# Will this change to a Trainium2 kernel pass its check?

The kernel runs 3 model parts in a row (qformer, siglip, santa) on the 8 cores of one Trainium2 chip. It is written with Tile and Bass and kept as a source tree under src/, which a build step joins into one file. The check builds it, runs it in the instruction-level simulator with the race detector on, and compares the outputs with a reference. The source before the change passes.

## The change

~~~diff
--- a/src/common/arena.py
+++ b/src/common/arena.py
@@ -2,7 +2,7 @@
 BF16, F32 = mybir.dt.bfloat16, mybir.dt.float32
 ZONES = {
     "const": 5120,
-    "vec": 23552,
+    "vec": 26624,
     "act": 21760,
     "a0": 22528,
     "a1": 22528,
--- a/src/common/matmul.py
+++ b/src/common/matmul.py
@@ -15,6 +15,13 @@
         rows = slice(base, base + in_.shape[0])
         ins = s.kit.pe.transpose(out, in_, s.kit.consts.eye[rows, rows])
     return s.mark("pe", ins)
+def columns(s, bank, pieces, out):
+    kit = s.kit
+    for col, first, row in pieces:
+        spot = kit.f32(bank)[first : first + row.shape[1], col : col + 1]
+        ins = kit.pe.matmul(spot, row, kit.consts.ones[:, 0:1], start=True, stop=True)
+    made = s.mark("pe", ins)
+    return copy(s, "dve", out[:, :], kit.f32(bank)[:, : out.shape[1]], [made])
 def add_col(s, engine, out, in_, col, after=(), scale=None):
     if engine == "act":
         return s.op("act", after, s.kit.act.activation, out, in_, ACT.Identity, bias=col)
--- a/src/common/order.py
+++ b/src/common/order.py
@@ -1,7 +1,7 @@
 from contextlib import contextmanager
 ENGINES = ("pe", "act", "dve", "pool")
-RING = 4
-VECTORS = 5
+RING = 8
+VECTORS = 4
 class Lines:
     def __init__(self, tc):
         names = [*ENGINES, *(f"load{k}" for k in range(RING)), *(f"vec{k}" for k in range(VECTORS))]
--- a/src/qformer/close.py
+++ b/src/qformer/close.py
@@ -53,7 +53,7 @@
         flipped = flips(s, [(spots[t], plan.xn[:, 3 * i + t :: K]) for t in range(3)], ready)
         for t in range(3):
             k = slice(3 * i + t, 3 * i + t + 1)
-            gain, bias = columns[:, 0, k], columns[:, 1, k]
+            gain, bias = columns[:, k], columns[:, slice(K + k.start, K + k.stop)]
             marks.append(affine_col(s, engine, out[:, 3 * i + t, :], spots[t], gain, bias, [flipped]))
     return marks
 
--- a/src/qformer/cross.py
+++ b/src/qformer/cross.py
@@ -8,8 +8,8 @@
     s.wait("pe", *normed)
     for at, cols in ((out[:, 0:128], A), (out[LOW, 128:256], B)):
         done = chain(s, at, [(plan.w_cq[:, t, cols], plan.x1T[:, t, :]) for t in range(c.TILES)])
-    a = add_col(s, "dve", plan.cq_a[:, :], out[:, 0:128], plan.b_cq[:, 0:1], [done], scale=c.SCALE)
-    return a, add_col(s, "dve", plan.cq_b[:, :], out[LOW, 128:256], plan.b_cq[LOW, 1:2], scale=c.SCALE)
+    a = add_col(s, "dve", plan.cq_a[:, :], out[:, 0:128], plan.cols_cross[:, 0:1], [done], scale=c.SCALE)
+    return a, add_col(s, "dve", plan.cq_b[:, :], out[LOW, 128:256], plan.cols_cross[LOW, 1:2], scale=c.SCALE)
 def head(plan, h):
     if h < 2:
         at = slice(h * 64, (h + 1) * 64)
--- a/src/qformer/layer.py
+++ b/src/qformer/layer.py
@@ -1,14 +1,16 @@
 from src.common.exchange import gather, scatter
 from src.common.matmul import preload, warm
 from src.common.order import section
-from src.qformer import close, cross, fold, mlp, selfattn, source
+from src.qformer import close, cross, fold, mlp, scalars, selfattn, source
 from src.siglip import config as after
 ROWS = "R p n -> S p R n"
 FIRST = (6, 1)
 def self_attention(kit, plan, wires):
     consts = kit.consts
     with section(kit, "self_attention") as s:
-        warm(s, 9, 7)
+        warm(s, 7, 7)
+        scalars.self_attention(s, plan, 6)
+        warm(s, 2, 7)
         turned = selfattn.turn(s, plan)
         scores, v_0, v_1 = selfattn.project(s, plan, turned)
         evacs = [source.turn(s, plan, 0, 2, "act")]
@@ -33,20 +35,24 @@
         s.banks([mixed[1]], 1)
         s.keep([marks[2]], plan.xs, plan.x, plan.xqT, plan.xsT, plan.w_q, plan.w_k, plan.w_v)
         s.keep([marks[2]], plan.q_a, plan.q_b, plan.k_a, plan.k_b)
-        s.keep([marks[2]], plan.v, plan.p, plan.pT, plan.b_q, plan.b_k, plan.b_v)
-        s.rest(plan.mem, plan.memT, *plan.soft.tensors, consts.eye, consts.zeros)
+        s.keep([marks[2]], plan.v, plan.p, plan.pT)
+        s.rest(plan.mem, plan.memT, plan.cols_self, *plan.soft.tensors, consts.eye, consts.zeros, consts.ones)
     wires.post("mix1", [gather(plan.all1[:, :, :], plan.mix1[:, :], ROWS)])
 def source_keys(kit, plan, wires, stream):
     with section(kit, "source_keys") as s:
         started = close.residual(s, FIRST, plan.b_o, plan.x)
+        biased = scalars.source(s, plan, 3)
         a = source.keys(s, plan, 2)
-        s.op("pool", (), kit.pool.tensor_copy, plan.norm_a[:, :, :], plan.norm_a16[:, :, :])
         gate = s.gate(a)
+        normed = scalars.first_norm(s, plan, 7)
         s.keep([a], plan.ck_a)
         s.banks([a], 2)
-        s.keep([started], plan.x, plan.b_o, kit.consts.eye, kit.consts.ones)
+        s.banks([biased], 3)
+        s.banks([normed], 7)
+        s.keep([started], plan.x, plan.b_o, kit.consts.eye)
+        s.keep([normed], kit.consts.ones)
         s.banks([started], *FIRST)
-        s.rest(plan.memT, plan.w_ck, plan.b_ck, plan.norm_a, plan.norm_a16)
+        s.rest(plan.memT, plan.w_ck, plan.cols_source)
     stream.batch("vec1", gate)
     wires.swap("keys a", source.swap(plan, "keys a"))
 def first_close(kit, plan, wires, stream):
@@ -59,8 +65,11 @@
         projected = close.project(s, plan, FIRST, plan.mixT, plan.w_o)
         gate = s.gate(projected[1])
         evac = []
-        fill = lambda: evac.append(source.third_head(s, plan, 4, paired))
-        normed = close.norm(s, plan, FIRST, (0, 3), projected, plan.x1T, plan.norm_a, fill)
+        def fill():
+            evac.append(source.third_head(s, plan, 4, paired))
+            evac.append(scalars.cross(s, plan, 7))
+        normed = close.norm(s, plan, FIRST, (0, 3), projected, plan.x1T, plan.cols_a, fill)
+        s.banks(evac[1:], 7)
         out = evac[0]()
         s.keep(out[:1], plan.ck_b)
         s.keep(out[1:], plan.v_2)
@@ -69,8 +78,8 @@
         s.banks([normed[2]], 0)
         s.banks([normed[5]], 3)
         s.banks([normed[2], normed[5]], *FIRST)
-        s.rest(plan.mixT, plan.xn, plan.w_o, plan.w_ck, plan.w_cv, plan.w_2, plan.memT, plan.b_ck)
-        s.rest(plan.norm_a, *plan.stats.tensors, kit.consts.eye, kit.consts.power)
+        s.rest(plan.mixT, plan.xn, plan.w_o, plan.w_ck, plan.w_cv, plan.w_2, plan.memT, plan.cols_source)
+        s.rest(plan.cols_a, *plan.stats.tensors, kit.consts.eye, kit.consts.power, kit.consts.ones)
     stream.batch("vec2", gate)
     wires.swap("keys b", source.swap(plan, "keys b"))
 SCORES = (4, 5, 6, 7, 0, 1)
@@ -94,12 +103,11 @@
         s.keep([asked[1]], plan.cq_a, plan.cq_b)
         s.keep(exps, plan.cp, plan.soft.sm)
         s.keep([exps[1], tops[1]], plan.soft.nb)
-        s.rest(plan.x1T, plan.w_cq, plan.b_cq, plan.ck_a, plan.v_2, plan.w_cv, plan.memT, kit.consts.eye)
+        s.rest(plan.x1T, plan.w_cq, plan.cols_cross, plan.ck_a, plan.v_2, plan.w_cv, plan.memT, kit.consts.eye)
     wires.swap("values", source.swap(plan, "values"))
     return exps
 def cross_attention(kit, plan, wires, stream):
     with section(kit, "cross_attention") as s:
-        s.op("pool", (), kit.pool.tensor_copy, plan.norm_c[:, :, :], plan.norm_c16[:, :, :])
         scored = cross.scores(s, plan, SCORES, (2,), ())
         gate = s.gate(scored[1])
         exps = [cross.exponentials(s, plan, 1, SCORES, ())]
@@ -113,7 +121,7 @@
         third = cross.turn(s, plan, 2, 4, cross.spread(s, plan, 2, exps[1]))
         turned.append(third("dve"))
         marks.append(cross.mix(s, plan, CROSS_MIX, 2, turned[2]))
-        mixed = selfattn.finish_mix(s, CROSS_MIX, marks, plan.b_cv, plan.mix2)
+        mixed = selfattn.finish_mix(s, CROSS_MIX, marks, plan.cols_cross[:, 2:4], plan.mix2)
         preload(s, kit.ACT.Gelu_apprx_tanh)
         s.keep(mixed, plan.mix2)
         s.banks([mixed[0]], 5)
@@ -124,7 +132,7 @@
         s.banks([turned[2]], 4)
         s.keep([scored[1]], plan.cq_b, plan.ck_b)
         s.keep([marks[2]], plan.cv, plan.cpT)
-        s.rest(plan.cp, plan.b_cv, plan.norm_c, plan.norm_c16)
+        s.rest(plan.cp, plan.cols_cross)
         s.rest(*plan.soft.tensors, kit.consts.eye, kit.consts.zeros, kit.consts.spill)
     stream.batch("w_up", gate)
     wires.post("mix2", [gather(plan.all2[:, :, :], plan.mix2[:, :], ROWS)])
@@ -134,6 +142,7 @@
         close.residual_turned(s, rows, plan.b_co, plan.x1T)
         pack.turn(s, 2)
         mlp.start(s, plan, sums)
+        s.wait("pe", scalars.second_norm(s, plan, 3))
         warmed = warm(s, 7, 3)
         picked = close.pick(s, plan, plan.all2)
         gate = s.gate(picked[0])
@@ -145,7 +154,7 @@
         projected = close.project(s, plan, rows, plan.mixT, plan.w_co)
         gate = s.gate(projected[1])
         s.keep(projected, plan.w_co)
-        normed = close.norm(s, plan, rows, (2, 3), projected, plan.x2T, plan.norm_c, lambda: warm(s, 10, 5))
+        normed = close.norm(s, plan, rows, (2, 3), projected, plan.x2T, plan.cols_c, lambda: warm(s, 10, 5))
         hid = [mlp.up(s, plan, pack, 0, banks[0], normed), mlp.up(s, plan, pack, 1, banks[1])]
         mlp.residual(s, plan, sums)
         for m in range(2, 6):
@@ -160,7 +169,7 @@
         s.banks([out[1]], 7)
         s.banks([hid[5]], 5, 6, 0, 1, 3)
         s.rest(plan.x2T, plan.mixT, plan.xn, plan.w_up, plan.w_down, plan.hid)
-        s.rest(pack.cols, plan.norm_c, *plan.stats.tensors, consts.eye, consts.power, consts.eye4, consts.zeros, consts.spill)
+        s.rest(pack.cols, plan.cols_c, *plan.stats.tensors, consts.eye, consts.power, consts.eye4, consts.zeros, consts.spill)
         s.banks([hid[5]], 2)
     stream.batch("w_o a of siglip", gate)
     wires.post("parts", [scatter(plan.parts[:, :], plan.part[:, :], "R (S r) n -> S (R r) n")])
--- a/src/qformer/loads.py
+++ b/src/qformer/loads.py
@@ -1,38 +1,28 @@
-from src.common.stream import by_blocks, by_rows, column, row
+from src.common.stream import by_blocks, by_rows, row
 from src.qformer import config as c
 def early_vectors(kit, plan):
     ins = kit.ins
-    heads = lambda name, low=(0, 64): head_columns(getattr(plan, name), ins["qformer_" + name], low)
-    b_o = row(plan.b_o, ins["qformer_b_o"])
-    return [*heads("b_k", (0,)), *heads("b_q", (0,))], heads("b_v"), [*heads("b_ck"), b_o, *columns(ins, plan.norm_a16, "a")]
+    rows = lambda *names: [row(getattr(plan, name), ins["qformer_" + name]) for name in names]
+    return rows("b_k", "b_q", "b_v"), rows("b_o", "b_ck", "g_a", "b_a")
 def source(kit, plan):
     ins = kit.ins
     load = lambda order, name: order(name, getattr(plan, name), ins["qformer_" + name])
-    mem = ins["qformer_mem"]
     yield "x", plan.xs, [(plan.xs[:, :, :], ins["qformer_x"].rearrange("(i p) n -> p i n", p=128))]
     yield from (load(by_blocks, name) for name in ("w_k", "w_q", "w_v"))
-    yield "mem", plan.mem, [(plan.mem[:, i, :], mem[i * 128 : (i + 1) * 128, :]) for i in range(4)]
+    yield load(by_blocks, "mem")
     yield load(by_blocks, "w_ck")
     yield "w_o", plan.w_o, mix_rows(plan.w_o, ins["qformer_w_o"])
     yield load(by_blocks, "w_cv")
     yield load(by_blocks, "w_cq")
-    cols = [part for name in ("b_cq", "b_cv") for part in head_columns(getattr(plan, name), ins["qformer_" + name])]
-    yield "vec1", None, cols
+    yield "vec1", None, [row(getattr(plan, name), ins["qformer_" + name]) for name in ("b_cq", "b_cv")]
     yield "w_co", plan.w_co, mix_rows(plan.w_co, ins["qformer_w_co"])
     yield load(by_blocks, "w_up")
     yield load(by_rows, "w_down")
 def late_vectors(kit, plan, pack):
     ins = kit.ins
     yield from pack.load_flat("b_up", ins["qformer_b_up"])
-    for name in ("b_co", "b_down", "g_m", "b_m"):
+    for name in ("b_co", "b_down", "g_m", "b_m", "g_c", "b_c"):
         yield row(getattr(plan, name), ins["qformer_" + name])
-    yield from columns(ins, plan.norm_c16, "c")
-def head_columns(tensor, src, low=(0, 64)):
-    third = [(tensor, tensor[h : h + 64, 1:2], src[128:192].unsqueeze(1)) for h in low]
-    return [(tensor, tensor[:, 0:1], src[0:128].unsqueeze(1)), *third]
-def columns(ins, tensor, name):
-    for i, kind in enumerate("gb"):
-        yield column(tensor, tensor[:, i, :], ins[f"qformer_{kind}_{name}"])
 def mix_rows(dst, src):
     grouped = src.rearrange("(g j) n -> j g n", j=c.COLS)
     pairs = src.rearrange("(j h r) n -> h r j n", h=2, r=c.COLS)
--- a/src/qformer/plan.py
+++ b/src/qformer/plan.py
@@ -91,15 +91,14 @@
         }
     def vectors(self, kit):
         row = lambda n: ([1, n], BF16)
-        items = dict.fromkeys(("b_q", "b_k", "b_v", "b_cq", "b_ck", "b_cv"), ([128, 2], BF16))
-        items |= {name: row(c.DIM) for name in ("b_o", "b_co", "b_down")}
-        items |= dict.fromkeys(("norm_a16", "norm_c16"), ([128, 2, c.TILES], BF16))
-        items |= dict.fromkeys(("norm_a", "norm_c"), ([128, 2, c.TILES], F32))
+        items = {name: row(c.COLS) for name in ("b_q", "b_k", "b_v", "b_cq", "b_ck", "b_cv")}
+        items |= {name: row(c.DIM) for name in ("b_o", "b_co", "b_down", "g_a", "b_a", "g_c", "b_c")}
+        items |= {f"cols_{name}": ([128, n], F32) for name, n in (("self", 6), ("source", 2), ("a", 12), ("cross", 4), ("c", 12))}
         items |= dict.fromkeys(("g_m", "b_m"), ([32, c.DIM], BF16))
         at = 0
         for name, tensor in kit.line_up("vec", items, at).items():
             setattr(self, name, tensor)
-        at = 6 * 32 + 3 * 2 * c.DIM + 2 * 32 + 2 * 64 + 2 * 2 * c.DIM
+        at = 6 * 384 + 7 * 2 * c.DIM + 3 * 32 + 2 * 64 + 2 * 2 * c.DIM
         self.soft = Soft(kit, "qs", "vec", at, 128, 12)
         self.stats = Stats(kit, "qn", "vec", at + Soft.size(12), 128, 3)
         self.end = at + Soft.size(12) + Stats.size(3)
--- /dev/null
+++ b/src/qformer/scalars.py
@@ -0,0 +1,31 @@
+from src.common.matmul import columns
+from src.qformer import config as c
+def heads(*rows):
+    pieces = []
+    for i, row in enumerate(rows):
+        third = row[:, 128:192]
+        pieces += [(2 * i, 0, row[:, 0:128]), (2 * i + 1, 0, third), (2 * i + 1, 64, third)]
+    return pieces
+def norm(gain, bias):
+    return [(i * c.TILES + k, 0, row[:, k :: c.TILES]) for i, row in enumerate((gain, bias)) for k in range(c.TILES)]
+def self_attention(s, plan, bank):
+    done = columns(s, bank, heads(plan.b_q, plan.b_k, plan.b_v), plan.cols_self)
+    s.keep([done], plan.b_q, plan.b_k, plan.b_v)
+    return done
+def source(s, plan, bank):
+    done = columns(s, bank, heads(plan.b_ck), plan.cols_source)
+    s.keep([done], plan.b_ck)
+    return done
+def first_norm(s, plan, bank):
+    done = columns(s, bank, norm(plan.g_a, plan.b_a), plan.cols_a)
+    s.keep([done], plan.g_a, plan.b_a, plan.cols_a)
+    return done
+def cross(s, plan, bank):
+    done = columns(s, bank, heads(plan.b_cq, plan.b_cv), plan.cols_cross)
+    s.keep([done], plan.b_cq, plan.b_cv, plan.cols_cross)
+    return done
+def second_norm(s, plan, bank):
+    done = columns(s, bank, norm(plan.g_c, plan.b_c), plan.cols_c)
+    s.keep([done], plan.g_c, plan.b_c, plan.cols_c)
+    return done
+
--- a/src/qformer/selfattn.py
+++ b/src/qformer/selfattn.py
@@ -28,10 +28,10 @@
     xq, _ = pick(s, plan, turned)
     columns(q[:, 0:128], plan.w_q, A, plan.xqT, after=[xq])
     q_done = columns(q[LOW, 128:256], plan.w_q, B, plan.xqT)
-    k_a_out = add_col(s, "act", plan.k_a[:, :], k_a, plan.b_k[:, 0:1], [k_a_done])
-    k_b_out = add_col(s, "act", plan.k_b[:, :], k_b, plan.b_k[LOW, 1:2], [k_b_done])
-    add_col(s, "dve", plan.q_a[:, :], q[:, 0:128], plan.b_q[:, 0:1], [q_done], scale=c.SCALE)
-    q_out = add_col(s, "dve", plan.q_b[:, :], q[LOW, 128:256], plan.b_q[LOW, 1:2], scale=c.SCALE)
+    k_a_out = add_col(s, "act", plan.k_a[:, :], k_a, plan.cols_self[:, 2:3], [k_a_done])
+    k_b_out = add_col(s, "act", plan.k_b[:, :], k_b, plan.cols_self[LOW, 3:4], [k_b_done])
+    add_col(s, "dve", plan.q_a[:, :], q[:, 0:128], plan.cols_self[:, 0:1], [q_done], scale=c.SCALE)
+    q_out = add_col(s, "dve", plan.q_b[:, :], q[LOW, 128:256], plan.cols_self[LOW, 1:2], scale=c.SCALE)
     v = []
     for i in range(2):
         out = kit.f32(i)[:, 0:192]
@@ -68,7 +68,7 @@
             turned[h - 1] = copy(s, *turned[h - 1])
     turned[2] = copy(s, *turned[2])
     marks = [mix_head(s, MIX, plan.v, plan.pT, 2, h, [turned[h], *v_marks]) for h in range(3)]
-    return marks, turned, finish_mix(s, MIX, marks, plan.b_v, plan.mix1)
+    return marks, turned, finish_mix(s, MIX, marks, plan.cols_self[:, 4:6], plan.mix1)
 MIX = (6, 1)
 def mix_head(s, banks, v, p_turned, tiles, h, after):
     low, high = slice(0, 64), slice(64, 128)
--- a/src/qformer/source.py
+++ b/src/qformer/source.py
@@ -14,7 +14,7 @@
 def keys(s, plan, bank):
     out = s.kit.f32(bank)
     done = chain(s, out, [(plan.w_ck[:, t, 0:128], plan.memT[:, t, :]) for t in range(K)])
-    return add_col(s, "dve", plan.ck_a[:, 0, :], out, plan.b_ck[:, 0:1], [done])
+    return add_col(s, "dve", plan.ck_a[:, 0, :], out, plan.cols_source[:, 0:1], [done])
 def pair_weights(s, plan):
     pool = s.kit.pool
     s.op("pool", (), pool.tensor_copy, plan.w_2[:, :, 0:64], plan.w_ck[:, :, 128:192])
@@ -22,7 +22,7 @@
 def third_head(s, plan, bank, paired):
     out = s.kit.f32(bank)
     done = chain(s, out, [(plan.w_2[:, t, :], plan.memT[:, t, :]) for t in range(K)], [paired])
-    k_out = lambda: add_col(s, "act", plan.ck_b[:, 0, :], out[LOW, :], plan.b_ck[LOW, 1:2], [done])
+    k_out = lambda: add_col(s, "act", plan.ck_b[:, 0, :], out[LOW, :], plan.cols_source[LOW, 1:2], [done])
     return lambda: (k_out(), copy(s, "dve", plan.v_2[HIGH, :], out[HIGH, :], [done]))
 def turn_back(s, plan, bank):
     spots = s.kit.bf16(bank)[:, 0:256].rearrange("p (m n) -> p m n", m=4)
--- a/src/schedule.py
+++ b/src/schedule.py
@@ -65,7 +65,7 @@
         zeros = kit.consts.fill(s)
         kit.read_half("dve")
         read = s.op("dve", (), kit.dve.memset, three.own32[:, ds(kit.half["dve"], 1)], 0.0)
-        for line, loads in zip(("vec0", "vec3", "vec4"), early_vectors(kit, one)):
+        for line, loads in zip(("vec0", "vec3"), early_vectors(kit, one)):
             small(s, line, "act", loads)
         built = kit.consts.build(s)
         s.keep([preload(s, kit.ACT.Exp, [zeros])], kit.consts.spill)
~~~

## Review

The diff changes RING from 4 to 8 and VECTORS from 5 to 4 in src/common/order.py and adds calls of s.keep and s.banks and alters the lists of s.rest. How do the lines, marks, waits, keep, banks and rest of src/common/order.py work, and which counts depend on RING and VECTORS?

~~~text
$ cat -n src/common/order.py | sed -n '1,80p'
1	from contextlib import contextmanager
2	ENGINES = ("pe", "act", "dve", "pool")
3	RING = 4
4	VECTORS = 5
5	class Lines:
6	    def __init__(self, tc):
7	        names = [*ENGINES, *(f"load{k}" for k in range(RING)), *(f"vec{k}" for k in range(VECTORS))]
8	        self.semaphores = {name: tc.alloc_semaphore(name) for name in names}
9	        self.gate, self.opened = tc.alloc_semaphore("gate"), 0
10	def whole(tensor):
11	    return tensor[tuple(slice(None) for _ in tensor.shape)]
12	class Section:
13	    def __init__(self, kit, lines, done):
14	        self.kit, self.lines, self.done = kit, lines, done
15	        self.count, self.reached = {}, {}
16	        self.engines = {"pe": kit.pe, "act": kit.act, "dve": kit.dve, "pool": kit.pool, "sp": kit.sp}
17	    def mark(self, line, ins, by=1):
18	        ins.then_inc(self.lines[line], by)
19	        self.count[line] = self.count.get(line, 0) + by
20	        return line, self.count[line]
21	    def wait(self, engine, *marks):
22	        for mark in marks:
23	            line, n = mark
24	            if self.reached.get((engine, line), 0) < n:
25	                self.engines[engine].wait_ge(self.lines[line], n)
26	                self.reached[engine, line] = n
27	    def op(self, engine, after, call, *args, **kwargs):
28	        self.wait(engine, *after)
29	        return self.mark(engine, call(*args, **kwargs))
30	    def gate(self, *marks):
31	        self.wait("pool", *marks)
32	        lines = self.kit.lines
33	        self.kit.pool.nop().then_inc(lines.gate, 1)
34	        lines.opened += 1
35	        return lines.opened
36	    def keep(self, marks, *tensors):
37	        for line, n in marks:
38	            self.done.setdefault((self.lines[line], n), []).extend(whole(t) for t in tensors)
39	    def rest(self, *tensors):
40	        self.keep([*self.count.items()], *tensors)
41	    def banks(self, marks, *numbers):
42	        self.keep(marks, *(self.kit.arena.banks[k] for k in numbers))
43	@contextmanager
44	def section(kit, name):
45	    done = {}
46	    with kit.tc.tile_critical(name=name, done=done):
47	        s = Section(kit, kit.lines.semaphores, done)
48	        yield s
49	        s.rest()
~~~

Order.py lines 37 to 49 register tensors under a (semaphore, count) pair in done, and lines 7 and 8 name and allocate one load semaphore per RING slot and one vec semaphore per VECTORS slot. Following RING, VECTORS and the line names from the diff: where does src/ use load lines, vec lines and the gate, and where are small and batch defined?

~~~text
$ grep -rnE 'RING|VECTORS|"vec[0-9]|vec\{|load\{|small\(|opened|def (batch|small|stream)|\.tile_critical|semaphores|done=|clear|MAX' src
src/schedule.py:62:    return [*loads[:at], ("vec2", None, vectors), *loads[at:]]
src/schedule.py:68:        for line, loads in zip(("vec0", "vec3", "vec4"), early_vectors(kit, one)):
src/schedule.py:69:            small(s, line, "act", loads)
src/schedule.py:72:        two.pack.clear(s)
src/common/stream.py:1:from src.common.order import RING, section
src/common/stream.py:5:    def batch(self, until, gate=None):
src/common/stream.py:20:                    line = f"load{self.turn % RING}"
src/common/stream.py:30:def small(s, line, queue, loads):
src/common/order.py:3:RING = 4
src/common/order.py:4:VECTORS = 5
src/common/order.py:7:        names = [*ENGINES, *(f"load{k}" for k in range(RING)), *(f"vec{k}" for k in range(VECTORS))]
src/common/order.py:8:        self.semaphores = {name: tc.alloc_semaphore(name) for name in names}
src/common/order.py:9:        self.gate, self.opened = tc.alloc_semaphore("gate"), 0
src/common/order.py:34:        lines.opened += 1
src/common/order.py:35:        return lines.opened
src/common/order.py:46:    with kit.tc.tile_critical(name=name, done=done):
src/common/order.py:47:        s = Section(kit, kit.lines.semaphores, done)
src/common/vectors.py:24:    def clear(self, s):
src/qformer/layer.py:50:    stream.batch("vec1", gate)
src/qformer/layer.py:74:    stream.batch("vec2", gate)
src/qformer/loads.py:20:    yield "vec1", None, cols
~~~

Order.py printed above names s.mark and s.op, which the new columns helper of the diff uses inside src/common/matmul.py. How do chain, copy, flips, warm and add_col use banks, marks and waits, and does any of them let the engine write a bank before an earlier reader has finished?

~~~text
$ cat -n src/common/matmul.py | sed -n '1,75p'
1	from concourse import mybir
2	ALU = mybir.AluOpType
3	ACT = mybir.ActivationFunctionType
4	def chain(s, out, pairs, after=(), start=True, stop=True, each=None):
5	    s.wait("pe", *after)
6	    last = len(pairs) - 1
7	    for i, (lhs_t, rhs) in enumerate(pairs):
8	        if each:
9	            s.wait("pe", each[i])
10	        ins = s.kit.pe.matmul(out, lhs_t, rhs, start=start and i == 0, stop=stop and i == last)
11	    return s.mark("pe", ins)
12	def flips(s, moves, after=(), base=0):
13	    s.wait("pe", *after)
14	    for out, in_ in moves:
15	        rows = slice(base, base + in_.shape[0])
16	        ins = s.kit.pe.transpose(out, in_, s.kit.consts.eye[rows, rows])
17	    return s.mark("pe", ins)
18	def add_col(s, engine, out, in_, col, after=(), scale=None):
19	    if engine == "act":
20	        return s.op("act", after, s.kit.act.activation, out, in_, ACT.Identity, bias=col)
21	    call = s.engines[engine].tensor_scalar
22	    if scale is None:
23	        return s.op(engine, after, call, out, in_, col, None, ALU.add)
24	    return s.op(engine, after, call, out, in_, col, scale, ALU.add, ALU.mult)
25	def preload(s, func, after=()):
26	    spill = s.kit.consts.spill[:, :]
27	    return s.op("act", after, s.kit.act.activation, spill, s.kit.consts.zeros[:, 0:1], func)
28	def warm(s, n, bank):
29	    kit = s.kit
30	    for _ in range(n):
31	        ins = kit.pe.matmul(kit.f32(bank), kit.consts.zeros[:, :128], kit.consts.zeros[:, :], start=True, stop=True)
32	    return s.mark("pe", ins)
33	def affine_col(s, engine, out, in_, gain, bias, after=()):
34	    if engine == "act":
35	        return s.op("act", after, s.kit.act.activation, out, in_, ACT.Identity, bias=bias, scale=gain)
36	    return s.op(engine, after, s.engines[engine].tensor_scalar, out, in_, gain, bias, ALU.mult, ALU.add)
37	def copy(s, engine, out, in_, after=(), scale=None):
38	    if scale is not None and engine != "act":
39	        return s.op(engine, after, s.engines[engine].tensor_scalar, out, in_, scale, None, ALU.mult)
40	    if engine == "act":
41	        return s.op("act", after, s.kit.act.activation, out, in_, ACT.Copy, scale=1.0 if scale is None else scale)
42	    return s.op(engine, after, s.engines[engine].tensor_copy, out, in_)
~~~

Matmul.py lines 4 to 42 show that the helpers wait on their after list, chain also on each, and warm on nothing; the columns helper of the diff waits on nothing on pe and marks dve last, and scalars.self_attention and scalars.first_norm are used without their mark being passed to the readers. Open hazards: unordered cols_ tiles, bank reuse, vec zone bytes, ring counts. The grep pointed to src/common/stream.py lines 5 to 30: how do the RING lines, gate and vec lines get incremented and released?

~~~text
$ cat -n src/common/stream.py | sed -n '1,60p'
1	from src.common.order import RING, section
2	class Stream:
3	    def __init__(self, kit, loads):
4	        self.kit, self.todo, self.turn = kit, list(loads), 0
5	    def batch(self, until, gate=None):
6	        kit = self.kit
7	        with section(kit, "stream") as s:
8	            if gate is not None:
9	                kit.sp.wait_ge(kit.lines.gate, gate)
10	            name, vectors = None, {}
11	            while name != until:
12	                name, tensor, parts = self.todo.pop(0)
13	                if name.startswith("vec"):
14	                    vectors.setdefault(name, []).extend(t for t, _, _ in parts)
15	                    for _, dst, src in parts:
16	                        s.mark(name, kit.sp.dma_start(dst, src), 16)
17	                    continue
18	                marks = []
19	                for dst, src in parts:
20	                    line = f"load{self.turn % RING}"
21	                    self.turn += 1
22	                    if s.count.get(line):
23	                        s.wait("sp", (line, s.count[line]))
24	                    marks.append(s.mark(line, kit.sp.dma_start(dst, src), 16))
25	                s.keep(marks, tensor)
26	            for line, tensors in vectors.items():
27	                s.keep([(line, s.count[line])], *unique(tensors))
28	def unique(tensors):
29	    return {id(tensor): tensor for tensor in tensors}.values()
30	def small(s, line, queue, loads):
31	    for _, dst, src in loads:
32	        mark = s.mark(line, s.engines[queue].dma_start(dst, src), 16)
33	    s.keep([mark], *unique(tensor for tensor, _, _ in loads))
34	def by_rows(name, tensor, src):
35	    return name, tensor, [(tensor[:, :, :], src.rearrange("(k p) n -> p k n", p=128))]
36	def by_blocks(name, tensor, src):
37	    return name, tensor, [(tensor[:, :, :], src.rearrange("(p k) n -> p k n", p=128))]
38	def column(tensor, dst, src):
39	    return tensor, dst, src.rearrange("(p k) -> p k", p=128)
40	def row(tensor, src, at=0):
41	    rows, n = tensor.shape[0], src.shape[0]
42	    src = src.unsqueeze(0)
43	    return tensor, tensor[:, at : at + n], src if rows == 1 else src.to_broadcast([rows, n])
~~~

The same grep pointed to lines 62 to 72 of src/schedule.py, where the diff drops the vec4 line and where the early vectors, consts.fill and consts.build run in one section. What order do the sections and streams run in?

~~~text
$ cat -n src/schedule.py | sed -n '30,109p'
30	        three = SantaPlan(kit, two.end)
31	        loads = [*qformer_source(kit, one), *siglip_source(kit, two), *santa_source(kit, three)]
32	        vectors = [*qformer_vectors(kit, one, two.pack), *siglip_vectors(kit, two), *santa_vectors(kit, three)]
33	        stream = Stream(kit, between(loads, vectors, "w_co"))
34	        wires = Exchange(kit, one.posts())
35	        start(kit, one, two, three)
36	        stream.batch("w_o")
37	        qformer.self_attention(kit, one, wires)
38	        qformer.source_keys(kit, one, wires, stream)
39	        qformer.first_close(kit, one, wires, stream)
40	        qformer.cross_start(kit, one, wires)
41	        qformer.cross_attention(kit, one, wires, stream)
42	        qformer.feed_forward(kit, one, wires, stream, two.pack)
43	        qformer.hand_over(kit, one, wires, stream)
44	        wires.close()
45	        wires = Exchange(kit, two.posts(one))
46	        qformer.rows_out(kit, one, wires)
47	        siglip.attend(kit, two, wires, stream, one.all_xn0T)
48	        siglip.feed_forward(kit, two, wires, stream, one.all_y0)
49	        qformer.output(kit, one)
50	        siglip.hand_over(kit, two, wires, stream, three)
51	        wires.close()
52	        wires = Exchange(kit, three.posts(two))
53	        siglip.rows_out(kit, two, wires)
54	        santa.columns(kit, three, wires, two.all_xn3T)
55	        santa.attend(kit, three, wires)
56	        siglip.output(kit, two)
57	        santa.finish(kit, three, wires, two.x2_cols)
58	        wires.close()
59	        santa.output(kit, three)
60	def between(loads, vectors, name):
61	    at = [load[0] for load in loads].index(name) + 1
62	    return [*loads[:at], ("vec2", None, vectors), *loads[at:]]
63	def start(kit, one, two, three):
64	    with section(kit, "start") as s:
65	        zeros = kit.consts.fill(s)
66	        kit.read_half("dve")
67	        read = s.op("dve", (), kit.dve.memset, three.own32[:, ds(kit.half["dve"], 1)], 0.0)
68	        for line, loads in zip(("vec0", "vec3", "vec4"), early_vectors(kit, one)):
69	            small(s, line, "act", loads)
70	        built = kit.consts.build(s)
71	        s.keep([preload(s, kit.ACT.Exp, [zeros])], kit.consts.spill)
72	        two.pack.clear(s)
73	        blank = s.op("pool", [built], kit.pool.memset, three.all_y2[:, :, :], 0.0)
74	        s.keep([blank], three.all_y2)
75	        s.wait("pool", read)
76	        santa_constants(s, three)
~~~

Matmul.py showed that the add_col readers of plan.cols_self wait on their after list, and the diff names selfattn.project with k_a on act and q on dve. Do lines 1 to 80 of src/qformer/selfattn.py contain a pe wait on a dve mark later than the columns copy, before k_a_done and before the mix writes bank 6?

~~~text
$ cat -n src/qformer/selfattn.py | sed -n '1,80p'
1	from concourse.bass import ds
2	from src.common.matmul import add_col, chain, copy, flips
3	from src.common.softmax import expo, inverse, peak, share
4	from src.qformer import config as c
5	K = c.TILES
6	A, B = slice(0, 128), slice(128, 192)
7	LOW = slice(0, 64)
8	def turn(s, plan):
9	    marks = []
10	    for bank in (0, 1):
11	        tiles = s.kit.bf16(bank)[:, : 3 * 256]
12	        spots = tiles.rearrange("p (k i n) -> p k i n", k=3, i=2)
13	        flipped = flips(s, [(spots[:, k, i, :], plan.xs[:, i, 3 * bank + k :: K]) for k in range(3) for i in range(2)])
14	        out = plan.xsT[:, 3 * bank : 3 * bank + 3, :].rearrange("p k n -> p (k n)")
15	        marks.append(copy(s, "dve", out, tiles, [flipped]))
16	    return marks
17	def pick(s, plan, turned):
18	    half = s.kit.half["dve"]
19	    xq = copy(s, "dve", plan.xqT[:, :, :], plan.xsT[:, :, ds(half * c.HALF, c.HALF)], turned)
20	    return xq, copy(s, "dve", plan.x[:, :], plan.xs[:, ds(half, 1), :].squeeze(1))
21	def project(s, plan, turned):
22	    kit = s.kit
23	    q, k_a, k_b = kit.f32(2), kit.f32(3)[:, 0:256], kit.f32(4)[LOW, 0:256]
24	    def columns(out, w, cols, x, **more):
25	        return chain(s, out, [(w[:, t, cols], x[:, t, :]) for t in range(K)], **more)
26	    k_a_done = columns(k_a, plan.w_k, A, plan.xsT, each=[turned[0]] * 3 + [turned[1]] * 3)
27	    k_b_done = columns(k_b, plan.w_k, B, plan.xsT)
28	    xq, _ = pick(s, plan, turned)
29	    columns(q[:, 0:128], plan.w_q, A, plan.xqT, after=[xq])
30	    q_done = columns(q[LOW, 128:256], plan.w_q, B, plan.xqT)
31	    k_a_out = add_col(s, "act", plan.k_a[:, :], k_a, plan.b_k[:, 0:1], [k_a_done])
32	    k_b_out = add_col(s, "act", plan.k_b[:, :], k_b, plan.b_k[LOW, 1:2], [k_b_done])
33	    add_col(s, "dve", plan.q_a[:, :], q[:, 0:128], plan.b_q[:, 0:1], [q_done], scale=c.SCALE)
34	    q_out = add_col(s, "dve", plan.q_b[:, :], q[LOW, 128:256], plan.b_q[LOW, 1:2], scale=c.SCALE)
35	    v = []
36	    for i in range(2):
37	        out = kit.f32(i)[:, 0:192]
38	        done = chain(s, out, [(plan.xsT[:, t, i * 128 : (i + 1) * 128], plan.w_v[:, t, :]) for t in range(K)])
39	        v.append((out, done))
40	        if i == 0:
41	            scores = score(s, plan, q_out, k_a_out, k_b_out)
42	    v_0 = copy(s, "dve", plan.v[:, 0, :], v[0][0], [v[0][1]])
43	    return scores, v_0, v[1]
44	def score(s, plan, q, k_a, k_b):
45	    out = [s.kit.f32(bank)[:, 0:256] for bank in (5, 6, 7)]
46	    parts = (slice(0, 64), slice(64, 128))
47	    marks = [chain(s, out[h], [(plan.q_a[at, :], plan.k_a[at, :])], [q, k_a]) for h, at in enumerate(parts)]
48	    marks.append(chain(s, out[2], [(plan.q_b[:, :], plan.k_b[:, :])], [k_b]))
49	    return [*zip(out, marks)]
50	def soften(s, plan, scores, v_1):
51	    soft, p = plan.soft, plan.p
52	    tops = [peak(s, soft, slice(h, h + 1), scores[h][0], [scores[h][1]]) for h in range(3)]
53	    exps = [expo(s, soft, h, p[:, h, :], scores[h][0], [tops[h]]) for h in range(3)]
54	    v_out = copy(s, "act", plan.v[:, 1, :], v_1[0], [v_1[1]])
55	    return exps, v_out
56	def mix(s, plan, exps, v_marks, fill):
57	    kit, soft, p = s.kit, plan.soft, plan.p
58	    banks, engines, turned = (4, 0, 5), ("dve", "dve", "act"), []
59	    for h in range(3):
60	        done = inverse(s, soft, slice(h, h + 1), [exps[h]])
61	        shared = share(s, "dve", soft, h, p[:, h, :], [done])
62	        tiles = kit.bf16(banks[h])[:, 0:256]
63	        moves = [(tiles[:, kt * 128 : (kt + 1) * 128], p[:, h, kt * 128 : (kt + 1) * 128]) for kt in range(2)]
64	        flipped = flips(s, moves, [shared])
65	        fill(h)
66	        turned.append((engines[h], plan.pT[:, 2 * h : 2 * h + 2, :].rearrange("p k n -> p (k n)"), tiles, [flipped]))
67	        if h:
68	            turned[h - 1] = copy(s, *turned[h - 1])
69	    turned[2] = copy(s, *turned[2])
70	    marks = [mix_head(s, MIX, plan.v, plan.pT, 2, h, [turned[h], *v_marks]) for h in range(3)]
71	    return marks, turned, finish_mix(s, MIX, marks, plan.b_v, plan.mix1)
72	MIX = (6, 1)
73	def mix_head(s, banks, v, p_turned, tiles, h, after):
74	    low, high = slice(0, 64), slice(64, 128)
75	    first, second = s.kit.f32(banks[0]), s.kit.f32(banks[1])
76	    whole = [(first[(low, high)[h], 0:128], slice(0, 128))] if h < 2 else [(second[low, 0:64], low), (second[high, 0:64], high)]
77	    s.wait("pe", *after)
78	    for spot, positions in whole:
79	        done = chain(s, spot, [(v[:, t, h * 64 : (h + 1) * 64], p_turned[:, tiles * h + t, positions]) for t in range(tiles)])
80	    return done
~~~

Order.py line 38 keys release by one mark, and the hunks of src/qformer/layer.py move keeps and banks around the new columns calls. In lines 1 to 80 of that file, which banks does each section use around banks 6, 3 and 7, and where are the dve copies from those banks ordered before other writers?

~~~text
$ cat -n src/qformer/layer.py | sed -n '1,80p'
1	from src.common.exchange import gather, scatter
2	from src.common.matmul import preload, warm
3	from src.common.order import section
4	from src.qformer import close, cross, fold, mlp, selfattn, source
5	from src.siglip import config as after
6	ROWS = "R p n -> S p R n"
7	FIRST = (6, 1)
8	def self_attention(kit, plan, wires):
9	    consts = kit.consts
10	    with section(kit, "self_attention") as s:
11	        warm(s, 9, 7)
12	        turned = selfattn.turn(s, plan)
13	        scores, v_0, v_1 = selfattn.project(s, plan, turned)
14	        evacs = [source.turn(s, plan, 0, 2, "act")]
15	        exps, v_1 = selfattn.soften(s, plan, scores, v_1)
16	        def fill(h):
17	            if h == 0:
18	                evacs.append(source.turn_rest(s, plan, 0, 3, "dve"))
19	            if h == 2:
20	                evacs.append(source.turn(s, plan, 1, 7, "dve"))
21	        marks, _, mixed = selfattn.mix(s, plan, exps, (v_0, v_1), fill)
22	        out = [evac() for evac in evacs]
23	        later = [
24	            source.turn(s, plan, 2, 4, "act"),
25	            source.turn(s, plan, 3, 0, "dve"),
26	            source.turn_rest(s, plan, 2, 5, "act"),
27	        ]
28	        out += [evac() for evac in later]
29	        for mark, bank in zip(out, (2, 3, 7, 4, 0, 5)):
30	            s.banks([mark], bank)
31	        s.keep(mixed, plan.mix1)
32	        s.banks([mixed[0]], 6)
33	        s.banks([mixed[1]], 1)
34	        s.keep([marks[2]], plan.xs, plan.x, plan.xqT, plan.xsT, plan.w_q, plan.w_k, plan.w_v)
35	        s.keep([marks[2]], plan.q_a, plan.q_b, plan.k_a, plan.k_b)
36	        s.keep([marks[2]], plan.v, plan.p, plan.pT, plan.b_q, plan.b_k, plan.b_v)
37	        s.rest(plan.mem, plan.memT, *plan.soft.tensors, consts.eye, consts.zeros)
38	    wires.post("mix1", [gather(plan.all1[:, :, :], plan.mix1[:, :], ROWS)])
39	def source_keys(kit, plan, wires, stream):
40	    with section(kit, "source_keys") as s:
41	        started = close.residual(s, FIRST, plan.b_o, plan.x)
42	        a = source.keys(s, plan, 2)
43	        s.op("pool", (), kit.pool.tensor_copy, plan.norm_a[:, :, :], plan.norm_a16[:, :, :])
44	        gate = s.gate(a)
45	        s.keep([a], plan.ck_a)
46	        s.banks([a], 2)
47	        s.keep([started], plan.x, plan.b_o, kit.consts.eye, kit.consts.ones)
48	        s.banks([started], *FIRST)
49	        s.rest(plan.memT, plan.w_ck, plan.b_ck, plan.norm_a, plan.norm_a16)
50	    stream.batch("vec1", gate)
51	    wires.swap("keys a", source.swap(plan, "keys a"))
52	def first_close(kit, plan, wires, stream):
53	    with section(kit, "first_pick") as s:
54	        picked = close.pick(s, plan, plan.all1)
55	        s.keep(picked, plan.mixT)
56	        s.rest(plan.all1)
57	    with section(kit, "first_close") as s:
58	        paired = source.pair_weights(s, plan)
59	        projected = close.project(s, plan, FIRST, plan.mixT, plan.w_o)
60	        gate = s.gate(projected[1])
61	        evac = []
62	        fill = lambda: evac.append(source.third_head(s, plan, 4, paired))
63	        normed = close.norm(s, plan, FIRST, (0, 3), projected, plan.x1T, plan.norm_a, fill)
64	        out = evac[0]()
65	        s.keep(out[:1], plan.ck_b)
66	        s.keep(out[1:], plan.v_2)
67	        s.banks(out, 4)
68	        s.keep([normed[2], normed[5]], plan.x1T)
69	        s.banks([normed[2]], 0)
70	        s.banks([normed[5]], 3)
71	        s.banks([normed[2], normed[5]], *FIRST)
72	        s.rest(plan.mixT, plan.xn, plan.w_o, plan.w_ck, plan.w_cv, plan.w_2, plan.memT, plan.b_ck)
73	        s.rest(plan.norm_a, *plan.stats.tensors, kit.consts.eye, kit.consts.power)
74	    stream.batch("vec2", gate)
75	    wires.swap("keys b", source.swap(plan, "keys b"))
76	SCORES = (4, 5, 6, 7, 0, 1)
77	CROSS_MIX = (5, 6)
78	def cross_start(kit, plan, wires):
79	    with section(kit, "cross_start") as s:
80	        asked = cross.queries(s, plan, 2, ())
~~~

In selfattn.py lines 13 to 31 the k chains wait on turned, dve marks taken after the columns copy, so cols_self is ordered. In source_keys keys waits on a pe mark (diff, source.py) while cols_source is written on dve just before, unwaited. Open hazards: that read, the vec zone, bank 3, semaphore total, ones. What do the pages say on two accesses of one engine?

~~~text
$ grep -rnE 'same engine|same-engine|program order|in-order|in order|pipelin|race detector|prefetch|overlap' docs
(library or docs, not printed)
~~~

The pages do bear on it: docs/trainium-docs/engines/02-vector-engine.md lines 313 to 354 speak of a same-engine read after write whose column is a per-partition scalar, and of held instructions. In source_keys the columns copy writes cols_source and the dve add_col in source.py reads it. Under those lines, does a dve tensor_scalar right after the copy need a wait, or is it held?

~~~text
$ cat -n docs/trainium-docs/engines/02-vector-engine.md | sed -n '313,360p'
(library or docs, not printed)
~~~

Line 325 of 02-vector-engine.md denies that a DVE op's DRAIN protects a same-engine read after write, and lines 333 to 340 model held instructions; the copy and add_col in source_keys both start at partition 0, so a hold depends on the earlier SBUF read. Does the race detector in lib/concourse report a same-engine pair without a wait, and does it count a held start as ordering?

~~~text
$ grep -rnE '[Rr]ace.{0,60}(same|engine|held)|same.engine|[^a-z]held[^a-z]|hold_next|detect_race' lib/concourse
(library or docs, not printed)
~~~

The printed 40 of 176 lines name detect_race_conditions but did not show how the detector treats a same-engine pair or a held start, so that stays open beside 02-vector-engine.md line 325. The diff moves the vec offset in plan.py and grows vec to 26624: which tiles lie in vec, which plan ends and assertions bound them, and who uses consts.ones?

~~~text
$ grep -rnE '"vec"|\.end\b|def (line_up|size|put|place)|assert|consts\.ones|ones\b.*=|return (32|sum)|at = .*\*|row = lambda|\bitems \|?=|Soft\.size|Stats\.size' src
src/schedule.py:29:        two = SiglipPlan(kit, one.end)
src/schedule.py:30:        three = SantaPlan(kit, two.end)
src/common/norm.py:12:    def size(chunks):
src/common/arena.py:5:    "vec": 23552,
src/common/arena.py:28:        return sum(ZONES.values())
src/common/arena.py:29:    def place(self, name, zone, at, shape, dtype=BF16):
src/common/arena.py:34:        assert at % 32 == 0 and at + need <= size, (name, zone, at, need, size)
src/common/arena.py:36:    def line_up(self, zone, items, at=0):
src/common/stream.py:13:                if name.startswith("vec"):
src/common/rows.py:9:        mark = chain(s, region(s.kit, bank), [(ones[:, :128], bias[:, at])], stop=False)
src/common/consts.py:22:        self.eye, self.eye4, self.ones, self.ones4, self.fold, self.power, *rest = at.values()
src/common/vectors.py:10:        self.rows = kit.place(f"{name}_rows", "vec", at, [n, 128])
src/common/vectors.py:11:        self.cols = kit.place(f"{name}_cols", "vec", at + 256, [128, n], F32)
src/common/vectors.py:13:    def size(rows):
src/common/softmax.py:12:    def size(n):
src/qformer/cross.py:15:        at = slice(h * 64, (h + 1) * 64)
src/qformer/cross.py:27:    kit, nb, at = s.kit, plan.soft.nb, 4 * h
src/qformer/cross.py:41:    kit, sm, at = s.kit, plan.soft.sm, 4 * h
src/qformer/layer.py:47:        s.keep([started], plan.x, plan.b_o, kit.consts.eye, kit.consts.ones)
src/qformer/layer.py:142:        s.rest(plan.x1T, plan.b_co, plan.b_down, consts.ones, consts.eye, consts.ones4, consts.zeros)
src/qformer/source.py:34:        at = slice((m + i) * 128, (m + i + 1) * 128)
src/qformer/mlp.py:6:    return rows.start(s, banks, s.kit.consts.ones4, plan.b_down)
src/qformer/close.py:9:    rows.start(s, banks, s.kit.consts.ones, bias)
src/qformer/close.py:12:    rows.start(s, banks, s.kit.consts.ones, bias)
src/qformer/close.py:27:            at = slice(q * 64, (q + 1) * 64)
src/qformer/plan.py:93:        row = lambda n: ([1, n], BF16)
src/qformer/plan.py:94:        items = dict.fromkeys(("b_q", "b_k", "b_v", "b_cq", "b_ck", "b_cv"), ([128, 2], BF16))
src/qformer/plan.py:95:        items |= {name: row(c.DIM) for name in ("b_o", "b_co", "b_down")}
src/qformer/plan.py:96:        items |= dict.fromkeys(("norm_a16", "norm_c16"), ([128, 2, c.TILES], BF16))
src/qformer/plan.py:97:        items |= dict.fromkeys(("norm_a", "norm_c"), ([128, 2, c.TILES], F32))
src/qformer/plan.py:98:        items |= dict.fromkeys(("g_m", "b_m"), ([32, c.DIM], BF16))
src/qformer/plan.py:100:        for name, tensor in kit.line_up("vec", items, at).items():
src/qformer/plan.py:102:        at = 6 * 32 + 3 * 2 * c.DIM + 2 * 32 + 2 * 64 + 2 * 2 * c.DIM
src/qformer/plan.py:103:        self.soft = Soft(kit, "qs", "vec", at, 128, 12)
src/qformer/plan.py:104:        self.stats = Stats(kit, "qn", "vec", at + Soft.size(12), 128, 3)
src/qformer/plan.py:105:        self.end = at + Soft.size(12) + Stats.size(3)
src/santa/layer.py:24:        s.rest(kit.consts.eye, kit.consts.ones, kit.consts.zeros)
src/santa/layer.py:47:        s.rest(x, plan.all_mix, plan.w_o, plan.b_o, kit.consts.eye, kit.consts.ones, kit.consts.zeros)
src/santa/close.py:6:    kit.pe.matmul(out, kit.consts.ones[:, rows], plan.b_o[:, :], start=True, stop=False)
src/santa/project.py:5:    s.op("pe", (), s.kit.pe.matmul, out, s.kit.consts.ones[:, :n], plan.b[:, :], start=True, stop=False)
(53 lines in all)
~~~

Arena.py line 34 asserts each tile inside its zone, plan.py lines 102 to 105 set one.end, from which schedule.py line 29 starts the Siglip plan, and layer.py line 142 and others release consts.ones; the Siglip and Santa vec ends were not shown. Where do those plans place their vec tiles and ends, what sizes do they give, and where does a bias slice such as finish_mix's get read?

~~~text
$ grep -rnE 'bias\[|line_up\("vec"|kit\.place\(.*"vec"|self\.end =|def __init__\(self, kit, |row\(c\.|def size|return .* \* n|return .*32|items = |at \+= |Rows\(|Vectors\(|Flat\(|^    DIM|^DIM|def finish_mix' src
src/common/norm.py:7:    def __init__(self, kit, name, zone, at, rows, chunks):
src/common/norm.py:12:    def size(chunks):
src/common/norm.py:13:        return (24 * chunks + 31) // 32 * 32 + 128
src/common/norm.py:45:        at += width
src/common/arena.py:43:            at += (need + 31) // 32 * 32
src/common/stream.py:3:    def __init__(self, kit, loads):
src/common/order.py:13:    def __init__(self, kit, lines, done):
src/common/rows.py:6:    return kit.f32(bank)[:rows, :CHUNK]
src/common/rows.py:9:        mark = chain(s, region(s.kit, bank), [(ones[:, :128], bias[:, at])], stop=False)
src/common/rows.py:17:    return [chain(s, region(kit, bank, 32), [(kit.consts.fold[:, :], parts[:, at])]) for bank, at in zip(banks, chunks)]
src/common/vectors.py:4:    def __init__(self, kit, name, at, rows):
src/common/vectors.py:10:        self.rows = kit.place(f"{name}_rows", "vec", at, [n, 128])
src/common/vectors.py:11:        self.cols = kit.place(f"{name}_cols", "vec", at + 256, [128, n], F32)
src/common/vectors.py:13:    def size(rows):
src/common/vectors.py:14:        return 256 + (4 * rows + 31) // 32 * 32
src/common/exchange.py:7:    def __init__(self, kit, posts):
src/common/softmax.py:7:    def __init__(self, kit, name, zone, at, rows, n):
src/common/softmax.py:12:    def size(n):
src/common/softmax.py:13:        return (4 * n + 31) // 32 * 32 * 3
src/qformer/selfattn.py:81:def finish_mix(s, banks, marks, bias, out):
src/qformer/selfattn.py:84:        add_col(s, "dve", out[:, 0:128], first, bias[:, 0:1], [marks[1]]),
src/qformer/selfattn.py:85:        add_col(s, "act", out[:, 128:192], second, bias[:, 1:2], [marks[2]]),
src/qformer/config.py:1:DIM = 768
src/qformer/plan.py:94:        items = dict.fromkeys(("b_q", "b_k", "b_v", "b_cq", "b_ck", "b_cv"), ([128, 2], BF16))
src/qformer/plan.py:95:        items |= {name: row(c.DIM) for name in ("b_o", "b_co", "b_down")}
src/qformer/plan.py:100:        for name, tensor in kit.line_up("vec", items, at).items():
src/qformer/plan.py:105:        self.end = at + Soft.size(12) + Stats.size(3)
src/santa/config.py:1:DIM = 2048
src/santa/plan.py:5:    def __init__(self, kit, vec_at):
src/santa/attention.py:38:    return [kit.f32((5, 6)[m // 4])[m % 4 * 32 : m % 4 * 32 + 32, : c.KEYS] for m in range(6)]
src/siglip/config.py:1:DIM = 1152
src/siglip/close.py:10:    return chain(s, s.kit.f32(bank)[:, 0:128], [(s.kit.consts.zeros[:, :128], plan.all_a[:, 7, :])])
src/siglip/plan.py:7:    def __init__(self, kit, vec_at):
src/siglip/plan.py:40:        at += 2 * 2 * c.DIM + 64 + 96
src/siglip/plan.py:43:        self.end = at + Soft.size(4) + Stats.size(6)
src/siglip/fold.py:8:    return summed, row_chunks.evacuate(s, ("act", "dve", "act"), banks, plan.y1, summed, rows=32)
src/siglip/attention.py:4:DIMS = slice(0, c.HEAD)
~~~

The last lines showed finish_mix at selfattn.py 84 and 85, on dve and act, with columns 0 and 1 of its bias; the vec total stays open. In source_keys the copy into cols_source and the dve add_col have no wait on a dve mark between them, and no differing start quadrant was seen. Does the check report that pair?

## Verdict

1. The change builds bias columns with one-row matmuls and a dve copy; before, DMA loaded the bias columns themselves, and small and batch registered them in done.
2. cols_self: selfattn.py 26 makes the k chain wait on turned, dve marks later than the copy, so act at 31 and 32 is ordered; q at 33 follows xq through q_done. Closed.
3. Bank 6: score waits on q (line 47), later than the copy. Closed. Banks 3 and 7 of source_keys are released on the copies' own marks; cols_c precedes the pe wait on second_norm. Likely safe.
4. Ring: stream.py 22 and 23 wait for the earlier load of a line inside the batch, so eight lines keep one pending load each. Closed. The semaphore total was not read.
5. vec: one.end becomes 16352 + 192 + 224 = 16768; arena.py 34 bounds it, but the later plans' sizes were not read. Open.
6. cols_source: source_keys writes it with the dve copy, then source.keys reads it as the per-partition scalar of a dve add_col whose after list is the pe mark of its chain. That chain is given no mark to wait on; Section.wait (order.py 21 to 26) adds none, and biased reaches s.banks, not keys. 02-vector-engine.md 325 denies that the DRAIN protects such a read. Start quadrants are 0 in both, and selfattn.py 84 likely reads from 0 too, so no hold is likely. This weighs most: likely a race.

Forecast: data race.

## The check

~~~text
tile_stack_qformer_siglip_santa.py: 40 modules, 1817 lines
E   concourse.bass_interp.WorkerRaceCondition: Worker process crashed during simulation: 1 (exit code 1), 2 (exit code 1), 3 (exit code 1), 4 (exit code 1), 5 (exit code 1), 6 (exit code 1), 7 (exit code 1), 8 (exit code 1)
E   Worker 1 raised bass_rust.RaceCondition: Single-core race (core 0)
E   READ(timed_kernel/cols_source_167) without proper synchronization with prior op WRITE(timed_kernel/cols_source_167) which is DVE instruction #33, but this READ is only synchronized with DVE instructions through #32.
E   Prior Instruction I-554 : DVE TensorCopy wait:S[dve]>=32 out=[dt.float32@timed_kernel/cols_source_167_set:[[2, 128], [1, 2]]] in=[dt.float32@bank3_set:[[512, 128], [1, 2]]]  update:S[dve]++1 layer=timed_kernel
E   Current Instruction I-567 : DVE TensorScalarPtr wait:S[DMAHOSTGEN0_88]>=16 out=[dt.bfloat16@timed_kernel/ck_a_130_set:[[1024, 128], [1, 512]]] in=[dt.float32@bank2_set:[[512, 128], [1, 512]], dt.float32@timed_kernel/cols_source_167_set:[[2, 128], [1, 1]]] op0=AluOpType.add reverse0=False op1=AluOpType.bypass reverse1=False apply_transpose=False is_tensor_scalar_addr=False is_scalar_tensor_tensor=False is_tensor_tensor_scan=False negate_second_output=False  update:S[dve]++1 layer=timed_kernel
E   Prior WRITE AP: PhysicalAccessPattern(ap=[[2, 128], [1, 2]], offset=0, dtype=dt.float32, dynamic_ap_info=None, memref='timed_kernel/cols_source_167', memsetref='timed_kernel/cols_source_167_set', shape_register=None, bass_ap=None)
E   Current READ AP: PhysicalAccessPattern(ap=[[2, 128], [1, 1]], offset=0, dtype=dt.float32, dynamic_ap_info=None, memref='timed_kernel/cols_source_167', memsetref='timed_kernel/cols_source_167_set', shape_register=None, bass_ap=None)
E   Shadow view of prior WRITE:321
E   Shadow view of current READ:371
E   Prior Instruction Traceback:
E     File "test_sim_stack_qformer_siglip_santa.py", line 1161, in test_tile_stack_qformer_siglip_santa
E       _rtest()
E     File "test_sim_stack_qformer_siglip_santa.py", line 867, in test_tile_stack_qformer_siglip_santa
E       _ret = tile_stack_qformer_siglip_santa_kernel(tc, ins, outs)
E     File "src/main.py:6, in tile_stack_qformer_siglip_santa_kernel
E       schedule__run(tc, ins, outs)
E     File "src/schedule.py:38, in schedule__run
E       qformer_layer__source_keys(kit, one, wires, stream)
E     File "src/qformer/layer.py:44, in qformer_layer__source_keys
E       biased = qformer_scalars__source(s, plan, 3)
E     File "src/qformer/scalars.py:16, in qformer_scalars__source
E       done = common_matmul__columns(s, bank, qformer_scalars__heads(plan.b_ck), plan.cols_source)
E     File "src/common/matmul.py:24, in common_matmul__columns
E       return common_matmul__copy(s, "dve", out[:, :], kit.f32(bank)[:, : out.shape[1]], [made])
E     File "src/common/matmul.py:49, in common_matmul__copy
E       return s.op(engine, after, s.engines[engine].tensor_copy, out, in_)
E     File "src/common/order.py:29, in op
E       return self.mark(engine, call(*args, **kwargs))
E   Current Instruction Traceback:
E     File "test_sim_stack_qformer_siglip_santa.py", line 1161, in test_tile_stack_qformer_siglip_santa
E       _rtest()
E     File "test_sim_stack_qformer_siglip_santa.py", line 867, in test_tile_stack_qformer_siglip_santa
E       _ret = tile_stack_qformer_siglip_santa_kernel(tc, ins, outs)
E     File "src/main.py:6, in tile_stack_qformer_siglip_santa_kernel
E       schedule__run(tc, ins, outs)
E     File "src/schedule.py:38, in schedule__run
E       qformer_layer__source_keys(kit, one, wires, stream)
E     File "src/qformer/layer.py:45, in qformer_layer__source_keys
E       a = qformer_source__keys(s, plan, 2)
E     File "src/qformer/source.py:17, in qformer_source__keys
...
E     File "src/common/order.py:29, in op
E       return self.mark(engine, call(*args, **kwargs))
E   caused by RuntimeError: in instruction I-567: OpDebugInfo(OpDebugInfoData { op_name: None, tensorizer_id: None, filename: Some("tile_stack_qformer_siglip_santa.py"), lineno: Some(203), bass_funcname: Some("common_order__Section.op"), kernel_name: Some("test_tile_stack_qformer_siglip_santa:timed_kernel"), 
E   (The other workers' errors are in this exception's `raised`, and on stderr.)
1 failed
~~~

## Finding the cause

The check reports a race: the dve read of cols_source in source.keys (layer.py 45) against the dve copy of scalars.source (layer.py 44), DVE instruction 33, where the read is synchronized through 32. This bears out step 6: no hold kept this pair from being reported. Does one dve wait on biased, placed ahead of the add_col, cure it, and does another hazard then appear?

The message names cols_source: DVE TensorCopy I-554 (layer.py 44, scalars.py 16, matmul.py 24) writes it as DVE instruction 33, and DVE TensorScalarPtr I-567 (layer.py 45, source.py 17) reads it as its pointer scalar while synchronized with DVE through 32. The add_col in source.keys has the pe mark of its own chain in its after list; that chain is given no mark to wait on, so the read does not wait for the copy. The detector did not take issue order on dve as an order for this pair. The diff hunk in source_keys set it off: biased goes to s.banks, which orders the release of bank 3, and not to the reader. Before the change b_ck was filled with its columns by DMA in the start section, where small registered it in done.

~~~diff
--- a/src/qformer/layer.py
+++ b/src/qformer/layer.py
@@ -42,6 +42,7 @@
     with section(kit, "source_keys") as s:
         started = close.residual(s, FIRST, plan.b_o, plan.x)
         biased = scalars.source(s, plan, 3)
+        s.wait("dve", biased)
         a = source.keys(s, plan, 2)
         gate = s.gate(a)
         normed = scalars.first_norm(s, plan, 7)
~~~

The kernel likely passes: dve waits for the copy's own mark before the add_col reads cols_source, and pe is not held by that wait. The remaining doubt is a hazard in a later section that the first failure hid, likely small, since cols_self, cols_cross and cols_c appear ordered.

~~~text
tile_stack_qformer_siglip_santa.py: 40 modules, 1818 lines
Relative error of output 0 in the simulator: 4.841e-03
Relative error of output 1 in the simulator: 5.892e-03
Relative error of output 2 in the simulator: 6.663e-03
1 passed
~~~

## Why

In source_keys, scalars.source makes a dve copy from bank 3 into cols_source, and source.keys then reads cols_source as the scalar of a dve add_col. The add_col's after list holds the pe mark of its own chain, and that chain is given no mark to wait on. The copy's mark, biased, went to s.banks but not to the reader. The check reported a RaceCondition: the write is DVE instruction 33, the read is synchronized through 32. With s.wait("dve", biased) placed between the two calls and nothing else altered, the check passed.

In these runs a dve read of a tile written by a dve copy failed where nothing the read awaited had waited for that copy, and held where dve awaited the copy's own mark, as pick in selfattn.py awaits turned before reading xsT.

Read before the verdict: src/common/order.py:1-80, src/common/matmul.py:1-75, src/common/stream.py:1-60, src/schedule.py:30-109, src/qformer/selfattn.py:1-80, src/qformer/layer.py:1-80, docs/trainium-docs/engines/02-vector-engine.md:313-360.
